# Will this change to a Trainium2 kernel pass its check?

The kernel runs 3 model parts in a row (qformer, siglip, santa) on the 8 cores of one Trainium2 chip. It is written with Tile and Bass and kept as a source tree under src/, which a build step joins into one file. The check builds it, runs it in the instruction-level simulator with the race detector on, and compares the outputs with a reference. The source before the change passes.

## The change

~~~diff
--- a/src/common/order.py
+++ b/src/common/order.py
@@ -1,7 +1,7 @@
 from contextlib import contextmanager
 ENGINES = ("pe", "act", "dve", "pool")
 RING = 8
-LEAVE = 2400
+LEAVE = 2000
 VECTORS = 3
 class Lines:
     def __init__(self, tc):
@@ -29,6 +29,14 @@
     def op(self, engine, after, call, *args, **kwargs):
         self.wait(engine, *after)
         return self.mark(engine, call(*args, **kwargs))
+    def early(self, engine, *tensors):
+        for tensor in tensors:
+            spot = tensor[(slice(0, 1),) * len(tensor.shape)]
+            if engine == "act":
+                zeros, copy = self.kit.consts.zeros, self.kit.ACT.Copy
+                self.keep([self.op("act", (), self.kit.act.activation, spot, zeros[0:1, 0:1], copy)], zeros)
+            else:
+                self.op(engine, (), self.engines[engine].memset, spot, 0.0)
     def gate(self, *marks, delay=0):
         self.wait("pool", *marks)
         lines = self.kit.lines
--- a/src/qformer/layer.py
+++ b/src/qformer/layer.py
@@ -116,7 +116,7 @@
         s.keep(scored[2:], plan.cq_b, plan.ck_b)
         s.rest(*plan.cp, *plan.soft.tensors, kit.consts.eye)
         s.rest(plan.x1T, plan.w_cq, plan.cols_a, plan.v_2, plan.w_cv, plan.memT)
-    stream.batch("w_down", gate, flight=3)
+    stream.batch("w_up", gate)
     wires.swap("values", source.swap(plan, "values"))
 def cross_attention(kit, plan, wires):
     with section(kit, "cross_attention") as s:
@@ -161,14 +161,14 @@
         s.rest(pack.cols, plan.cols_c, *plan.stats.tensors, consts.eye, consts.power, consts.eye4, consts.ones, consts.ones4)
         s.banks([hid[5]], 2)
         pace(s, 9, 5)
-    stream.batch("w_o a of siglip")
     wires.post("parts", [scatter(plan.parts[:, :], plan.part[:, :], "R (S r) n -> S (R r) n")])
 def hand_over(kit, plan, wires, stream):
     consts = kit.consts
-    stream.batch("w_o b of siglip", kit.lines.opened + 1)
+    stream.batch("w_o a of siglip", kit.lines.opened + 1)
     with section(kit, "fold") as s:
         s.gate(delay=LEAVE)
         preload(s, kit.ACT.Exp)
+        s.early("dve", plan.stats.tensors[0], plan.rows, plan.y0, plan.wide, plan.xn0T)
         summed, rows = fold.rows(s, plan, (5, 6))
         s.keep(summed[1:], plan.parts)
         pace(s, 15, 1)
--- a/src/qformer/loads.py
+++ b/src/qformer/loads.py
@@ -1,4 +1,4 @@
-from src.common.stream import by_blocks, row
+from src.common.stream import by_blocks, by_rows, row
 from src.qformer import config as c
 def early_vectors(kit, plan):
     ins = kit.ins
@@ -10,15 +10,11 @@
     yield "x", plan.xs, [(plan.xs[:, :, :], ins["qformer_x"].rearrange("(i p) n -> p i n", p=128))]
     yield from (load(by_blocks, name) for name in ("w_k", "w_q", "w_v"))
     yield "w_o", plan.w_o, mix_rows(plan.w_o, ins["qformer_w_o"])
-    yield load(by_blocks, "mem")
-    yield load(by_blocks, "w_ck")
-    yield load(by_blocks, "w_cv")
-    yield load(by_blocks, "w_cq")
+    yield from (load(by_blocks, name) for name in ("mem", "w_ck", "w_cv", "w_cq"))
     yield "w_co", plan.w_co, mix_rows(plan.w_co, ins["qformer_w_co"])
     up = ins["qformer_w_up"].rearrange("(p k) n -> p k n", p=128)
     yield "w_up", plan.w_up, [(plan.w_up[:, k, :], up[:, k, :]) for k in range(c.TILES)]
-    down = ins["qformer_w_down"].rearrange("(k p) n -> p k n", p=128)
-    yield "w_down", plan.w_down, [(plan.w_down[:, k : k + 2, :], down[:, k : k + 2, :]) for k in range(0, c.TILES, 2)]
+    yield load(by_rows, "w_down")
 def late_vectors(kit, plan, pack):
     ins = kit.ins
     yield from pack.load_flat("b_up", ins["qformer_b_up"])
--- a/src/santa/layer.py
+++ b/src/santa/layer.py
@@ -12,6 +12,9 @@
     return gate
 def columns(kit, plan, wires, pack, received):
     with section(kit, "santa_project") as s:
+        for engine in ("act", "dve"):
+            s.early(engine, plan.hT)
+        s.early("dve", plan.sent)
         joined = project.join(s, plan, 6)
         project.start(s, plan)
         pace(s, 7, 3)
@@ -28,6 +31,8 @@
     stream.batch("w_o of santa", kit.lines.opened + 1)
     with section(kit, "santa_attention") as s:
         s.gate(delay=LEAVE)
+        s.early("act", plan.k_row)
+        s.early("dve", plan.q)
         attention.start_scores(s, plan)
         turned = attention.turn_keys(s, plan, range(6), (0, 1, 7, 2, 3, 4))
         keys = [attention.keep_keys(s, plan, turned[n::2], engine)[-1] for n, engine in enumerate(("act", "dve"))]
@@ -45,10 +50,11 @@
     wires.post("mix", [gather(plan.all_mix[:, :, :], plan.mix[:, :], ROWS)])
 def finish(kit, plan, wires, x):
     with section(kit, "santa_close") as s:
+        s.early("dve", plan.y2)
         warm(s, 2, 2)
         close.residual(s, plan, x)
         touch(s, 2, plan.w_o[:, 15, :])
-        pace(s, 8, 2)
+        pace(s, 9, 2)
         done = close.project(s, plan)
         s.keep([done], plan.y2)
         s.banks([done], 1, 2)
--- a/src/santa/loads.py
+++ b/src/santa/loads.py
@@ -7,9 +7,9 @@
     yield "w_kv of santa", plan.w_kv, [*zip(spots, tiles)]
     yield "w_q of santa", plan.w, [(plan.w[:, :, 0 : c.COLS], ins["santa_w_q"].rearrange("(k p) n -> p k n", p=128))]
     k, v = (ins[f"santa_{name}_past"][:, 0, :, :] for name in "kv")
-    yield "k of santa", plan.k, [(plan.k[:, :, :, :], k.rearrange("(m i) (p j) e -> (i p) m j e", i=2, j=5))]
     pairs, rest = v[:, 0:256, :].rearrange("b (p j) e -> p b j e", j=2), v[:, 256:320, :].rearrange("b s e -> s b e")
     yield "v of santa", plan.v, [(plan.v[:, :, 0:2, :], pairs), (plan.v[0:64, :, 2, :], rest)]
+    yield "k of santa", plan.k, [(plan.k[:, :, :, :], k.rearrange("(m i) (p j) e -> (i p) m j e", i=2, j=5))]
     yield by_rows("w_o of santa", plan.w_o, ins["santa_w_o"])
 def late_vectors(kit, pack):
     for name in ("g_a", "b_a"):
--- a/src/siglip/fold.py
+++ b/src/siglip/fold.py
@@ -3,19 +3,23 @@
 from src.common.norm import finish_statistics, turn_once
 from src.siglip import config as c
 TWICE = 896
+CHUNKS = row_chunks.cuts(3)
 def rows(s, plan, banks):
+    kit, st = s.kit, plan.stats.view(7, 16).st
     summed = row_chunks.fold(s, banks, plan.parts)
-    return summed, row_chunks.evacuate(s, ("act", "dve", "act"), banks, plan.y1, summed, rows=32)
+    edge, out, n = TWICE - CHUNKS[2].start, [], 3
+    for i, bank in enumerate(banks):
+        chunk, after = row_chunks.region(kit, bank, 16), [summed[i]]
+        for piece in ([chunk] if i < 2 else [chunk[:, :edge], chunk[:, edge:]]):
+            seen = s.op("dve", after, kit.dve.bn_stats, st[:, 6 * n : 6 * n + 6], piece)
+            n += 1
+        out.append(copy(s, "act", plan.y1[:, CHUNKS[i]], row_chunks.region(kit, bank, 32), [seen]))
+    return summed, s.op("dve", [seen], kit.dve.tensor_copy, st[:, 0:18], st[:, 18:36]), out
 def widen(s, plan):
     copy(s, "pool", plan.y1_wide[:, : c.DIM], plan.y1[0:16, :])
     return copy(s, "pool", plan.y1_wide[:, c.DIM :], plan.y1[0:16, :TWICE])
-def hand_over(s, plan, bank, eps, rows):
-    kit, stats = s.kit, plan.stats.view(5, 16)
-    st, cuts = stats.st, (0, 448, TWICE, c.DIM)
-    for i in range(3):
-        entry, chunk = st[:, 12 + 6 * i : 18 + 6 * i], plan.y1[0:16, cuts[i] : cuts[i + 1]]
-        seen = s.op("dve", rows[: i + 2], kit.dve.bn_stats, entry, chunk)
-    again = s.op("dve", [seen], kit.dve.tensor_copy, st[:, 0:12], st[:, 12:24])
-    root = finish_statistics(s, stats, eps, again)
-    return turn_once(s, stats, root, plan.wide[:, :], plan.y1[0:16, :], bank, plan.xn3T)
+def hand_over(s, plan, bank, eps, seen, rows):
+    root = finish_statistics(s, plan.stats.view(7, 16), eps, seen)
+    s.wait("dve", *rows)
+    return turn_once(s, plan.stats.view(7, 16), root, plan.wide[:, :], plan.y1[0:16, :], bank, plan.xn3T)
 
--- a/src/siglip/layer.py
+++ b/src/siglip/layer.py
@@ -7,6 +7,8 @@
 from src.siglip import config as c
 def attend(kit, plan, wires, received):
     with section(kit, "siglip_attention") as s:
+        for engine in ("act", "dve"):
+            s.early(engine, plan.hT)
         pace(s, 11, 0)
         arrived = attention.arrive(s, plan, received)
         q_out, k_out, v_done, scored = attention.project(s, plan, arrived)
@@ -27,7 +29,7 @@
     wires.post("mix3", [scatter(plan.all_a[:, :, :], plan.mix_a[:, :, :], "R p S n -> S p R n"), thin])
 def feed_forward(kit, plan, wires, stream, all_y0):
     rows, sums, banks = (5, 6, 7), (3, 4, 2), (6, 7, 0, 1, 5)
-    stream.batch("w_q of santa", kit.lines.opened + 1)
+    stream.batch("v of santa", kit.lines.opened + 1)
     with section(kit, "siglip_feed_forward") as s:
         s.gate(delay=LEAVE)
         preload(s, kit.ACT.Gelu_apprx_tanh)
@@ -59,12 +61,14 @@
     stream.batch("k of santa", gate)
     with section(kit, "siglip_fold") as s:
         preload(s, kit.ACT.Exp)
+        s.early("act", plan.y1)
+        s.early("dve", plan.stats.tensors[0], plan.wide, plan.xn3T)
         weights = project.turn_kv(s, next_plan, 6)
         pace(s, 8, 0)
-        summed, rows = fold.rows(s, plan, (3, 4, 2))
+        summed, seen, rows = fold.rows(s, plan, (3, 4, 2))
         s.keep(summed[2:], plan.parts)
-        pace(s, 10, 1)
-        done = fold.hand_over(s, plan, 5, after.EPS, rows)
+        pace(s, 9, 1)
+        done = fold.hand_over(s, plan, 5, after.EPS, seen, rows)
         s.keep([done], plan.xn3T)
         s.keep(rows, plan.y1)
         s.banks(rows, 3, 2, 4)
@@ -73,9 +77,7 @@
         s.rest(plan.y1, plan.wide, next_plan.w_kv, *plan.stats.tensors[:4])
         s.rest(kit.consts.fold, kit.consts.eye, kit.consts.power)
     wires.post("xn3", [gather(plan.all_xn3T[:, :, :], plan.xn3T[:, :], "R p n -> S p R n")])
-    stream.batch("v of santa", kit.lines.opened + 1)
     with section(kit, "siglip_widen") as s:
-        s.gate(delay=LEAVE)
         s.keep([fold.widen(s, plan)], plan.y1_wide, plan.y1)
     wires.post("cols3", [scatter(plan.x2_cols[:, :], plan.y1_wide[:, :], "R r (S n) -> S (R r) n")])
 def rows_out(kit, plan, wires):
--- a/src/siglip/plan.py
+++ b/src/siglip/plan.py
@@ -38,8 +38,8 @@
         self.b_o, self.b_down = lay("vec", vectors, at).values()
         at += 2 * 2 * c.DIM
         self.soft = Soft(kit, "ss", "vec", at, 128, 4)
-        self.stats = Stats(kit, "sn", "vec", at + Soft.size(4), 128, 6)
-        self.end = at + Soft.size(4) + Stats.size(6)
+        self.stats = Stats(kit, "sn", "vec", at + Soft.size(4), 128, 7)
+        self.end = at + Soft.size(4) + Stats.size(7)
     def w_down(self, m):
         tile = self.w_down_a[:, m, :] if m < c.EARLY_DOWN else self.w_down_b[:, m - c.EARLY_DOWN, :]
         return tile[: c.hidden(m), :]
~~~

## Review

The diff adds early to src/common/order.py, which issues one-element memsets or activations through op with no awaited marks, and it lowers LEAVE from 2400 to 2000. Starting from that hunk: what do wait, mark, op, keep, rest and gate in this file actually order, and what does self.engines hold?

~~~text
$ cat -n src/common/order.py | sed -n '1,80p'
1	from contextlib import contextmanager
2	ENGINES = ("pe", "act", "dve", "pool")
3	RING = 8
4	LEAVE = 2400
5	VECTORS = 3
6	class Lines:
7	    def __init__(self, tc):
8	        names = [*ENGINES, *(f"load{k}" for k in range(RING)), *(f"vec{k}" for k in range(VECTORS))]
9	        self.semaphores = {name: tc.alloc_semaphore(name) for name in names}
10	        self.gate, self.opened = tc.alloc_semaphore("gate"), 0
11	def whole(tensor):
12	    return tensor[tuple(slice(None) for _ in tensor.shape)]
13	class Section:
14	    def __init__(self, kit, lines, done):
15	        self.kit, self.lines, self.done = kit, lines, done
16	        self.count, self.reached, self.first, self.fixed = {}, {}, None, {}
17	        self.engines = {"pe": kit.pe, "act": kit.act, "dve": kit.dve, "pool": kit.pool, "sp": kit.sp}
18	    def mark(self, line, ins, by=1):
19	        ins.then_inc(self.lines[line], by)
20	        self.count[line] = self.count.get(line, 0) + by
21	        self.first = self.first or (line, self.count[line])
22	        return line, self.count[line]
23	    def wait(self, engine, *marks):
24	        for mark in marks:
25	            line, n = mark
26	            if self.reached.get((engine, line), 0) < n:
27	                self.engines[engine].wait_ge(self.lines[line], n)
28	                self.reached[engine, line] = n
29	    def op(self, engine, after, call, *args, **kwargs):
30	        self.wait(engine, *after)
31	        return self.mark(engine, call(*args, **kwargs))
32	    def gate(self, *marks, delay=0):
33	        self.wait("pool", *marks)
34	        lines = self.kit.lines
35	        self.kit.pool.nop(**({"cycle_cnt": delay} if delay else {})).then_inc(lines.gate, 1)
36	        lines.opened += 1
37	        return lines.opened
38	    def keep(self, marks, *tensors):
39	        for t in tensors:
40	            if id(t) in self.kit.fixed:
41	                self.fixed[id(t)] = t
42	        for line, n in marks:
43	            more = [whole(t) for t in tensors if id(t) not in self.fixed]
44	            self.done.setdefault((self.lines[line], n), []).extend(more)
45	    def rest(self, *tensors):
46	        self.keep([*self.count.items()], *tensors)
47	    def banks(self, marks, *numbers):
48	        self.keep(marks, *(self.kit.arena.banks[k] for k in numbers))
49	@contextmanager
50	def section(kit, name):
51	    done = {}
52	    with kit.tc.tile_critical(name=name, done=done):
53	        s = Section(kit, kit.lines.semaphores, done)
54	        yield s
55	        s.rest()
56	        if s.fixed:
57	            line, n = s.first
58	            done.setdefault((s.lines[line], n), []).extend(whole(t) for t in s.fixed.values())
~~~

order.py shows that wait emits wait_ge just for given marks, so an early access with no marks has no semaphore wait from this file; keep and rest fill the done map of tile_critical, and keep also records fixed tensors. The diff pairs act and dve earlies on one hT spot, and plan.stats grows to seven slots with st[:, 0:18] copied from 18:36. How does finish_statistics, imported from src/common/norm.py in the fold hunk, read st?

~~~text
$ cat -n src/common/norm.py | sed -n '1,60p'
1	from concourse import mybir
2	from src.common.arena import F32
3	from src.common.matmul import copy, flips
4	ALU = mybir.AluOpType
5	ACT = mybir.ActivationFunctionType
6	class Stats:
7	    def __init__(self, kit, name, zone, at, rows, chunks):
8	        f32 = lambda n: ([rows, n], F32)
9	        sizes = (("st", 6 * chunks), ("mv", 2), ("ve", 1), ("rs", 1), ("nm", 1))
10	        self.tensors = list(kit.line_up(zone, {f"{name}_{k}": f32(n) for k, n in sizes}, at).values())
11	    @staticmethod
12	    def size(chunks):
13	        return (24 * chunks + 31) // 32 * 32 + 128
14	    def view(self, chunks, rows):
15	        st, mv, ve, rs, nm = self.tensors
16	        return View(st[:rows, : 6 * chunks], mv[:rows, :], ve[:rows, :], rs[:rows, :], nm[:rows, :])
17	class View:
18	    def __init__(self, st, mv, ve, rs, nm):
19	        self.st, self.mv, self.ve, self.rs, self.nm = st, mv, ve, rs, nm
20	def statistics(s, stats, chunks, eps, after):
21	    seen = [
22	        s.op("dve", after[i], s.kit.dve.bn_stats, stats.st[:, 6 * i : 6 * i + 6], chunk) for i, chunk in enumerate(chunks)
23	    ]
24	    return finish_statistics(s, stats, eps, seen[-1]), seen
25	def finish_statistics(s, stats, eps, seen):
26	    kit, rows = s.kit, stats.rs.shape[0]
27	    seen = s.op("dve", [seen], kit.dve.bn_aggr, stats.mv, stats.st)
28	    seen = s.op("dve", [seen], kit.dve.tensor_scalar, stats.ve, stats.mv[:, 1:2], eps, None, ALU.add)
29	    root = s.op("pool", [seen], kit.pool.tensor_tensor, stats.rs, stats.ve, kit.consts.power[:rows, :], ALU.pow)
30	    return root
31	def shift(s, stats, root):
32	    return s.op("dve", [root], s.kit.dve.scalar_tensor_tensor, stats.nm, stats.mv[:, 0:1], -1.0, stats.rs, ALU.mult, ALU.mult)
33	def normalize(s, engine, stats, out, in_, after):
34	    kit = s.kit
35	    if engine == "act":
36	        return s.op("act", after, kit.act.activation, out, in_, ACT.Identity, bias=stats.nm, scale=stats.rs)
37	    call = s.engines[engine].tensor_scalar
38	    return s.op(engine, after, call, out, in_, stats.mv[:, 0:1], stats.rs, ALU.subtract, ALU.mult)
39	def turn_once(s, stats, root, normed, part, bank, out, columns=lambda t: slice(t * 128, (t + 1) * 128)):
40	    rows, n = part.shape
41	    tiles, done = n // 128, normalize(s, "dve", stats, normed, part, [root])
42	    turned = s.kit.bf16(bank)[:, : tiles * rows]
43	    moves = [(turned[:, t * rows : (t + 1) * rows], normed[:, columns(t)]) for t in range(tiles)]
44	    return copy(s, "dve", out[:, :], turned, [flips(s, moves, [done])])
~~~

norm.py shows bn_aggr taking the whole st view, seven entries of six for view(7, 16), with normalize and copy in turn_once on dve. The qformer/layer.py hunk puts dve earlies on plan.rows, plan.y0, plan.wide and plan.xn0T ahead of fold.rows(s, plan, (5, 6)). Starting from that fold name: which engine writes plan.rows and plan.y0 in src/qformer/fold.py, and after which marks?

~~~text
$ cat -n src/qformer/fold.py | sed -n '1,40p'
1	from src.common import rows as row_chunks
2	from src.common.norm import finish_statistics, statistics, turn_once
3	from src.qformer import config as c
4	from src.qformer.close import CHUNKS
5	def rows(s, plan, banks):
6	    kit, alu, stats = s.kit, s.kit.ALU, plan.stats.view(2, 32)
7	    chunks = [row_chunks.region(kit, bank, 32) for bank in banks]
8	    marks = row_chunks.fold(s, banks, plan.parts)
9	    root, _ = statistics(s, stats, chunks, c.EPS, [[m] for m in marks])
10	    call, done = kit.dve.scalar_tensor_tensor, []
11	    centred = [
12	        s.op("dve", (), call, plan.rows[:, at], chunks[i], stats.mv[:, 0:1], plan.g_m[:, at], alu.subtract, alu.mult)
13	        for i, at in enumerate(CHUNKS)
14	    ]
15	    for i, at in enumerate(CHUNKS):
16	        after, out, in_ = [centred[i], root], plan.y0[:, at], plan.rows[:, at]
17	        done.append(s.op("dve", after, call, out, in_, stats.rs, plan.b_m[:, at], alu.mult, alu.add))
18	    return marks, done
19	def hand_over(s, plan, bank, eps, columns, rows):
20	    kit, stats = s.kit, plan.stats.view(3, 32)
21	    for i, at in enumerate(CHUNKS):
22	        seen = s.op("dve", [rows[i]], kit.dve.bn_stats, stats.st[:, 6 + 6 * i : 12 + 6 * i], plan.y0[:, at])
23	    again = s.op("dve", [seen], kit.dve.tensor_copy, stats.st[:, 0:6], stats.st[:, 6:12])
24	    root = finish_statistics(s, stats, eps, again)
25	    return turn_once(s, stats, root, plan.wide[:, :], plan.y0[:, :], bank, plan.xn0T, columns)
~~~

The diff places earlies on hT, sent, y2, k_row, q, y1, wide, xn3T, xn0T, rows, y0 and plan.stats.tensors[0]. The question is which lines of src/ write or place hT, sent, k_row and y2, since an act and dve pair on hT is unordered in order.py.

~~~text
$ grep -rnE '\bhT\b|\.sent\b|k_row|\by2\b|plan\.q\b|xn0T|\.y0\b|plan\.rows\b' src
src/schedule.py:50:        siglip.attend(kit, two, wires, one.all_xn0T)
src/qformer/layer.py:176:        s.keep(rows, plan.y0)
src/qformer/layer.py:177:        s.keep([done], plan.xn0T)
src/qformer/layer.py:179:        s.rest(plan.rows, plan.wide, plan.y0, plan.g_m, plan.b_m, *plan.stats.tensors[:4])
src/qformer/layer.py:181:    wires.post("xn0", [gather(plan.all_xn0T[:, :, :], plan.xn0T[:, :], ROWS)])
src/qformer/layer.py:186:    wires.post("y0", [gather(plan.all_y0[:, :, :], plan.y0[:, :], "R (t r) n -> S (R r) t n", t=2)])
src/qformer/plan.py:75:                "xn0T": bf(128, 32 * c.TILES),
src/qformer/plan.py:76:                "all_xn0T": bf(128, 8, 32 * c.TILES),
src/qformer/plan.py:91:            "xn0": [self.all_xn0T[:, :, :]],
src/qformer/fold.py:12:        s.op("dve", (), call, plan.rows[:, at], chunks[i], stats.mv[:, 0:1], plan.g_m[:, at], alu.subtract, alu.mult)
src/qformer/fold.py:16:        after, out, in_ = [centred[i], root], plan.y0[:, at], plan.rows[:, at]
src/qformer/fold.py:22:        seen = s.op("dve", [rows[i]], kit.dve.bn_stats, stats.st[:, 6 + 6 * i : 12 + 6 * i], plan.y0[:, at])
src/qformer/fold.py:25:    return turn_once(s, stats, root, plan.wide[:, :], plan.y0[:, :], bank, plan.xn0T, columns)
src/santa/layer.py:10:        s.keep([s.op("pool", (), kit.pool.memset, plan.q[:, :, :], 0.0)], plan.q)
src/santa/layer.py:21:        s.keep([sent], plan.sent)
src/santa/layer.py:24:        s.rest(received, plan.hT, plan.w, plan.b, pack.cols)
src/santa/layer.py:26:    wires.post("qkv", [scatter(plan.received[:, :, :], plan.sent[:, :], "R (S b) n -> S b R n")])
src/santa/layer.py:43:        s.rest(plan.received, plan.q, plan.k, plan.k_row, plan.kT, plan.v, plan.p, plan.pT, plan.own, plan.far)
src/santa/layer.py:53:        s.keep([done], plan.y2)
src/santa/layer.py:56:    wires.to_first("y2", lambda rank: [(plan.all_y2[:, rank, :], plan.y2[:, :])])
src/santa/close.py:12:    return copy(s, "dve", plan.y2[:, :], out, [done])
src/santa/project.py:16:        out = plan.hT[:, t, :].rearrange("p (R r) -> p R r", r=16)
src/santa/project.py:23:    pairs = [(plan.hT[:, t, :], plan.w[:, t, :]) for t in range(c.TILES)]
src/santa/project.py:25:    return copy(s, "dve", plan.sent[:, :], out, [done])
src/santa/plan.py:13:            **lay("kv", {"t_hT": bf(128, c.TILES, c.ROWS), "t_q": bf(128, c.BLOCK, 32), "k_row": bf(c.BLOCK, 128)}),
src/santa/plan.py:39:            "y2": [self.all_y2[:, :, :]],
src/santa/attention.py:24:    row = copy(s, "act", plan.k_row[:, :].rearrange("p (R n) -> p R n", R=8), part(0))
src/santa/attention.py:31:    key = flips(s, [(turned, plan.k_row[:, :])], [row])
src/santa/attention.py:34:        q_out = copy(s, "dve", plan.q[:, i::2, 16 * i : 16 * i + 16], by_pair[:, i, :, :], [flipped], scale=c.SCALE)
src/santa/attention.py:46:        marks.append(chain(s, out, [(plan.q[:, b, :], plan.kT[:, b, :]) for b in (2 * m, 2 * m + 1)], start=False))
src/siglip/layer.py:23:        s.rest(plan.hT, plan.w_q, plan.w_k, plan.w_v, plan.q, plan.k, plan.v, plan.p, plan.pT)
src/siglip/plan.py:18:                    "hT": bf(128, c.TILES, c.POSITIONS),
src/siglip/attention.py:10:        out = plan.hT[:, t, :].rearrange("p (t R r) -> p t R r", t=2, r=16)
src/siglip/attention.py:17:    pairs = lambda w, h: [(w[:, t, head(h)], plan.hT[:, t, :]) for t in range(c.TILES)]
src/siglip/attention.py:23:        q_out = add_col(s, "dve", plan.q[:, h, :], at, pack.col("b_q", h, DIMS), [q_done], c.SCALE)
src/siglip/attention.py:28:    rows = lambda i: [(plan.hT[:, t, i * 128 : (i + 1) * 128], plan.w_v[:, t, :]) for t in range(c.TILES)]
src/siglip/attention.py:36:        out, q = s.kit.f32(bank)[:, 0:256], plan.q[:, h, i * 128 : (i + 1) * 128]
~~~

qformer/fold.py shows rows and y0 written on dve, with the first bn_stats awaiting a pe mark alone and following the early memset of st[0:1, 0:1] on the same engine. So this is open: does the race detector order two writes of one engine by program order, and two writes of one value by act and dve at all?

~~~text
$ grep -rnE '[Rr]ace.{0,60}(engine|order|write|detect)|(same engine|program order|in order).{0,100}(race|semaphore|overlap|write|pipelin|complet)|tile_critical.{0,60}(first|wait|semaphore|early)' docs
(library or docs, not printed)
~~~

The grep shows siglip/attention.py:10 and santa/project.py:16 slicing plan.hT for writing. The two hT earlies by act and dve hit the same spot: how do the real writers in src/siglip/attention.py divide hT between engines, and what marks do they wait for before overwriting that spot?

~~~text
$ cat -n src/siglip/attention.py | sed -n '1,34p'
1	from src.common.matmul import add_col, affine_col, chain, copy, flips, warm
2	from src.common.softmax import expo, inverse, peak, share
3	from src.siglip import config as c
4	DIMS = slice(0, c.HEAD)
5	UNITS = [(h, i) for h in range(c.HEADS) for i in range(2)]
6	def arrive(s, plan, received):
7	    grouped = received[:, :, :].rearrange("p R (k t r) -> p k t R r", k=c.ONCE_TILES, t=2)
8	    marks = []
9	    for t in range(c.TILES):
10	        out = plan.hT[:, t, :].rearrange("p (t R r) -> p t R r", t=2, r=16)
11	        cols = plan.pack.col("g_a", t), plan.pack.col("b_a", t)
12	        marks.append(affine_col(s, ("dve", "act")[t % 2], out, grouped[:, t % c.ONCE_TILES, :, :, :], *cols))
13	    return marks
14	def project(s, plan, arrived):
15	    kit, pack = s.kit, plan.pack
16	    head = lambda h: slice(h * c.HEAD, (h + 1) * c.HEAD)
17	    pairs = lambda w, h: [(w[:, t, head(h)], plan.hT[:, t, :]) for t in range(c.TILES)]
18	    q, k, v = kit.f32(1)[DIMS, :], [kit.f32(b)[DIMS, 0:256] for b in (2, 4)], kit.f32(3)
19	    for h in range(c.HEADS):
20	        q_done = chain(s, q[:, h * 256 : (h + 1) * 256], pairs(plan.w_q, h), each=None if h else arrived)
21	    for h in range(c.HEADS):
22	        at = q[:, h * 256 : (h + 1) * 256]
23	        q_out = add_col(s, "dve", plan.q[:, h, :], at, pack.col("b_q", h, DIMS), [q_done], c.SCALE)
24	    k_out = []
25	    for h, engine in enumerate(("act", "dve")):
26	        done = chain(s, k[h], pairs(plan.w_k, h))
27	        k_out.append(add_col(s, engine, plan.k[:, h, :], k[h], pack.col("b_k", h, DIMS), [done]))
28	    rows = lambda i: [(plan.hT[:, t, i * 128 : (i + 1) * 128], plan.w_v[:, t, :]) for t in range(c.TILES)]
29	    chain(s, v[:, 0 : c.COLS], rows(0))
30	    scored = score(s, plan, q_out, k_out)
31	    v_done = chain(s, v[:, c.COLS : 2 * c.COLS], rows(1))
32	    return q_out, k_out, v_done, scored
33	def score(s, plan, q_out, k_out):
34	    units = []
~~~

siglip/attention.py lines 10 to 12 give tile 0 of hT to dve and tile 1 to act, so the act early and the dve affine_col both write the spot of tile 0 with no awaited mark between. The docs grep pointed to programming-models/02-tile.md lines 118 to 170 on sections. Does a section with a done map add waits inside its body?

~~~text
$ cat -n docs/trainium-docs/programming-models/02-tile.md | sed -n '116,176p'
(library or docs, not printed)
~~~

The docs grep also pointed to engines/02-vector-engine.md lines 333 to 354, on unwaited pairs of vector instructions. Does the vector engine order a memset and a later overlapping write of bn_stats or affine_col on dve without a wait?

~~~text
$ cat -n docs/trainium-docs/engines/02-vector-engine.md | sed -n '322,358p'
(library or docs, not printed)
~~~

02-tile.md shows that Tile adds no waits between instructions of a body, even on one engine, and that the kernel must order them. The write rule stays open: does the race detector in the library report write-after-write, same engine or across engines?

~~~text
$ grep -rnE 'write.after.write|\bWAW\b|WriteAfterWrite|[Rr]ace ?[Dd]etector.{0,120}(write|same.engine|in.order|orders)|class .*Race' lib/concourse
(library or docs, not printed)
~~~

The same-engine and cross-engine write rules may sit in the docs as well; order.py line 23's wait and norm.py line 22 put no dve wait between an early memset and a bn_stats write. Which lines of docs speak of write-after-write or of what the detector flags between compute instructions?

~~~text
$ grep -rnE '[Ww]rite-after-write|\bWAW\b|race detector (flags|reports|checks|orders|treats|does|sees|counts|knows)|detect_race|race_detect' docs
(library or docs, not printed)
~~~

The grep gave no write-after-write rule. Do the stub lines of lib/concourse/race_detector.pyi state which pairs of accesses count as a race, and whether one engine's program order or equal written values excuse a pair such as the two earlies on hT?

~~~text
$ cat -n lib/concourse/race_detector.pyi | sed -n '100,175p'
(library or docs, not printed)
~~~

siglip/attention.py line 12 calls affine_col, which it imports at line 1 from src.common.matmul, with no marks shown in the call. Does affine_col wait on anything by default, so that the dve write of tile 0 of hT comes after the act early?

~~~text
$ cat -n src/common/matmul.py | sed -n '1,75p'
1	from concourse import mybir
2	ALU = mybir.AluOpType
3	ACT = mybir.ActivationFunctionType
4	def chain(s, out, pairs, after=(), start=True, stop=True, each=None):
5	    s.wait("pe", *after)
6	    last = len(pairs) - 1
7	    for i, (lhs_t, rhs) in enumerate(pairs):
8	        if each:
9	            s.wait("pe", each[i])
10	        ins = s.kit.pe.matmul(out, lhs_t, rhs, start=start and i == 0, stop=stop and i == last)
11	    return s.mark("pe", ins)
12	def flips(s, moves, after=(), base=0):
13	    s.wait("pe", *after)
14	    for out, in_ in moves:
15	        rows = slice(base, base + in_.shape[0])
16	        ins = s.kit.pe.transpose(out, in_, s.kit.consts.eye[rows, rows])
17	    return s.mark("pe", ins)
18	def columns(s, bank, pieces, out):
19	    kit = s.kit
20	    for col, first, row in pieces:
21	        spot = kit.f32(bank)[first : first + row.shape[1], col : col + 1]
22	        ins = kit.pe.matmul(spot, row, kit.consts.ones[:, 0:1], start=True, stop=True)
23	    made = s.mark("pe", ins)
24	    return lambda engine: copy(s, engine, out[:, :], kit.f32(bank)[:, : out.shape[1]], [made])
25	def add_col(s, engine, out, in_, col, after=(), scale=None):
26	    if engine == "act":
27	        return s.op("act", after, s.kit.act.activation, out, in_, ACT.Identity, bias=col)
28	    call = s.engines[engine].tensor_scalar
29	    if scale is None:
30	        return s.op(engine, after, call, out, in_, col, None, ALU.add)
31	    return s.op(engine, after, call, out, in_, col, scale, ALU.add, ALU.mult)
32	def preload(s, func, after=()):
33	    consts = s.kit.consts
34	    mark = s.op("act", after, s.kit.act.activation, consts.spill[:, :], consts.zeros[:, 0:1], func)
35	    s.keep([mark], consts.spill)
36	    if s.kit.fixed:
37	        s.keep([mark], consts.zeros)
38	    return mark
39	def warm(s, n, bank):
40	    zeros = s.kit.consts.zeros
41	    for _ in range(n):
42	        ins = s.kit.pe.matmul(s.kit.f32(bank), zeros[:, :128], zeros[:, :], start=True, stop=True)
43	    mark = s.mark("pe", ins)
44	    s.keep([mark], zeros)
45	    return mark
46	def touch(s, bank, weights):
47	    zeros, n = s.kit.consts.zeros, weights.shape[1]
48	    return chain(s, s.kit.f32(bank)[:, :n], [(zeros[:, :128], weights)])
49	PAUSE = 300
50	def pace(s, rounds, bank):
51	    kit, zeros = s.kit, s.kit.consts.zeros
52	    if s.count.get("pe"):
53	        s.wait("pe", ("pe", s.count["pe"]))
54	    kit.pe.nop(cycle_cnt=1)
55	    for k in range(rounds):
56	        ins = kit.pe.matmul(kit.f32(bank), zeros[:, :128], zeros[:, :], start=True, stop=True)
57	        if k < rounds - 1:
58	            kit.pe.nop(cycle_cnt=PAUSE)
59	    paced = s.mark("pe", ins)
60	    s.banks([paced], bank)
61	    s.keep([paced], zeros)
62	    return paced
63	def affine_col(s, engine, out, in_, gain, bias, after=()):
64	    if engine == "act":
65	        return s.op("act", after, s.kit.act.activation, out, in_, ACT.Identity, bias=bias, scale=gain)
66	    return s.op(engine, after, s.engines[engine].tensor_scalar, out, in_, gain, bias, ALU.mult, ALU.add)
67	def copy(s, engine, out, in_, after=(), scale=None):
68	    if scale is not None and engine != "act":
69	        return s.op(engine, after, s.engines[engine].tensor_scalar, out, in_, scale, None, ALU.mult)
70	    if engine == "act":
71	        return s.op("act", after, s.kit.act.activation, out, in_, ACT.Copy, scale=1.0 if scale is None else scale)
72	    return s.op(engine, after, s.engines[engine].tensor_copy, out, in_)
~~~

The RaceDetector stub lines did not state which pairs of accesses race. matmul.py lines 63 to 66 show that affine_col passes an empty after to op, so tile 0 of hT gets no wait from there. The question now is whether the check reports the unordered act and dve writes of hT[0, 0, 0], or another fault such as a slot cycle from the reordered batches, which stays unread.

## Verdict

1. The change adds early writes, moves several load batches, removes the gate of siglip_widen, and rewrites the siglip fold statistics.
2. Before it, siglip/attention.py lines 9 to 12 gave tile 0 of hT to dve and tile 1 to act, on separate bytes, with PE waiting for each mark at matmul.py line 9.
3. Now siglip_attention runs early on act and then on dve over hT[0:1, 0:1, 0:1]. Both calls pass an empty after to op, and order.py lines 23 to 31 emit a wait just for given marks. The dve affine_col of tile 0 covers that element too and has no marks (matmul.py line 66). 02-tile.md says that Tile adds no waits between the instructions of a section body. The act zero is therefore unordered with both dve writes and could even land last. This risk weighs most and likely comes out as a race. santa_project adds the same pair; its writer's engine was not read.
4. In qformer/layer.py the early memset of st is followed by a bn_stats on dve that awaits a pe mark alone (norm.py line 22). Whether the detector excuses one engine's writes was not found.
5. The siglip statistics are ordered: the tensor_copy of st waits for seen, and the added wait on rows precedes normalize.
6. Open: slot cycles from the moved batches, the removed gate, the larger Stats placement, and the rank of zeros[0:1, 0:1] against hT's spot.

Forecast: data race.

## The check

~~~text
tile_stack_qformer_siglip_santa.py: 40 modules, 1899 lines
E   concourse.bass_interp.WorkerRaceCondition: Worker process crashed during simulation: 1 (exit code 1), 2 (exit code 1), 3 (exit code 1), 4 (exit code 1), 5 (exit code 1), 6 (exit code 1), 7 (exit code 1), 8 (exit code 1)
E   Worker 1 raised bass_rust.RaceCondition: Single-core race (core 0)
E   WRITE(timed_kernel/qn_st_180) without proper synchronization with prior op WRITE(timed_kernel/qn_st_180) which is DVE instruction #78, but this WRITE is only synchronized with DVE instructions through #77.
E   Prior Instruction I-1637 : DVE Memset wait:S[pe]>=126 out=[dt.float32@timed_kernel/qn_st_180_set:[[18, 1], [1, 1]]] mode=Const constant=0  update:S[dve]++1 layer=timed_kernel
E   Current Instruction I-1645 : DVE BNStats wait:S[pe]>=127 out=[dt.float32@timed_kernel/qn_st_180_set:[[18, 32], [1, 6]]] in=[dt.float32@bank45_set+512:[[1024, 32], [1, 384]]]  update:S[dve]++1 layer=timed_kernel
E   Prior WRITE AP: PhysicalAccessPattern(ap=[[18, 1], [1, 1]], offset=0, dtype=dt.float32, dynamic_ap_info=None, memref='timed_kernel/qn_st_180', memsetref='timed_kernel/qn_st_180_set', shape_register=None, bass_ap=None)
E   Current WRITE AP: PhysicalAccessPattern(ap=[[18, 32], [1, 6]], offset=0, dtype=dt.float32, dynamic_ap_info=None, memref='timed_kernel/qn_st_180', memsetref='timed_kernel/qn_st_180_set', shape_register=None, bass_ap=None)
E   Shadow view of prior WRITE:909
E   Shadow view of current WRITE:928
E   Prior Instruction Traceback:
E     File "test_sim_stack_qformer_siglip_santa.py", line 1161, in test_tile_stack_qformer_siglip_santa
E       _rtest()
E     File "test_sim_stack_qformer_siglip_santa.py", line 867, in test_tile_stack_qformer_siglip_santa
E       _ret = tile_stack_qformer_siglip_santa_kernel(tc, ins, outs)
E     File "src/main.py:6, in tile_stack_qformer_siglip_santa_kernel
E       schedule__run(tc, ins, outs)
E     File "src/schedule.py:46, in schedule__run
E       qformer_layer__hand_over(kit, one, wires, stream)
E     File "src/qformer/layer.py:171, in qformer_layer__hand_over
E       s.early("dve", plan.stats.tensors[0], plan.rows, plan.y0, plan.wide, plan.xn0T)
E     File "src/common/order.py:39, in early
E       self.op(engine, (), self.engines[engine].memset, spot, 0.0)
E     File "src/common/order.py:31, in op
E       return self.mark(engine, call(*args, **kwargs))
E   Current Instruction Traceback:
E     File "test_sim_stack_qformer_siglip_santa.py", line 1161, in test_tile_stack_qformer_siglip_santa
E       _rtest()
E     File "test_sim_stack_qformer_siglip_santa.py", line 867, in test_tile_stack_qformer_siglip_santa
E       _ret = tile_stack_qformer_siglip_santa_kernel(tc, ins, outs)
E     File "src/main.py:6, in tile_stack_qformer_siglip_santa_kernel
E       schedule__run(tc, ins, outs)
E     File "src/schedule.py:46, in schedule__run
E       qformer_layer__hand_over(kit, one, wires, stream)
E     File "src/qformer/layer.py:172, in qformer_layer__hand_over
E       summed, rows = qformer_fold__rows(s, plan, (5, 6))
E     File "src/qformer/fold.py:9, in qformer_fold__rows
E       root, _ = common_norm__statistics(s, stats, chunks, qformer_config__EPS, [[m] for m in marks])
E     File "src/common/norm.py:22, in common_norm__statistics
E       s.op("dve", after[i], s.kit.dve.bn_stats, stats.st[:, 6 * i : 6 * i + 6], chunk) for i, chunk in enumerate(chunks)
E     File "src/common/order.py:31, in op
E       return self.mark(engine, call(*args, **kwargs))
E   caused by RuntimeError: in instruction I-1645: OpDebugInfo(OpDebugInfoData { op_name: None, tensorizer_id: None, filename: Some("tile_stack_qformer_siglip_santa.py"), lineno: Some(218), bass_funcname: Some("common_order__Section.op"), kernel_name: Some("test_tile_stack_qformer_siglip_santa:timed_kernel"), 
E   (The other workers' errors are in this exception's `raised`, and on stderr.)
1 failed
~~~

## Finding the cause

The check names an unordered pair on dve: the early memset of qn_st, instruction 78, and the bn_stats, synchronized with dve only through 77, so this pair on one engine did need a wait. The same early also pairs act and dve on hT. Following src/santa/project.py:16 from the earlier grep: which engine writes which tile of hT in santa, and after what?

~~~text
$ cat -n src/santa/project.py | sed -n '1,30p'
1	from src.common.matmul import affine_col, chain, copy, flips
2	from src.santa import config as c
3	def start(s, plan):
4	    out, n = s.kit.f32(2)[: c.ROWS, : c.COLS + 2 * c.THIN], c.ROWS
5	    s.op("pe", (), s.kit.pe.matmul, out, s.kit.consts.ones[:, :n], plan.b[:, :], start=True, stop=False)
6	def turn_kv(s, plan, bank):
7	    spots = s.kit.bf16(bank)[:, : 2 * c.THIN * c.TILES].rearrange("p (n i) -> p n i", n=c.THIN)
8	    return flips(s, [(spots[:, n, :], plan.w_kv[:, n :: c.THIN]) for n in range(c.THIN)])
9	def join(s, plan, bank):
10	    turned = s.kit.bf16(bank)[:, : 2 * c.THIN * c.TILES].rearrange("p (n i k) -> p k i n", i=2, k=c.TILES)
11	    return copy(s, "dve", plan.w[:, :, c.COLS :].rearrange("p k (i n) -> p k i n", i=2), turned)
12	def arrive(s, plan, pack, received):
13	    grouped = received[:, 0:6, :].rearrange("p R (k r) -> p k R r", k=c.ONCE_TILES)
14	    marks = []
15	    for t in range(c.TILES):
16	        out = plan.hT[:, t, :].rearrange("p (R r) -> p R r", r=16)
17	        cols = pack.col("g_a of santa", t), pack.col("b_a of santa", t)
18	        engine = ("dve", "act")[t % 2 and t != 13]
19	        marks.append(affine_col(s, engine, out, grouped[:, t % c.ONCE_TILES, :, :], *cols))
20	    return marks
21	def project(s, plan, arrived):
22	    out = s.kit.f32(2)[: c.ROWS, : c.COLS + 2 * c.THIN]
23	    pairs = [(plan.hT[:, t, :], plan.w[:, t, :]) for t in range(c.TILES)]
24	    done = chain(s, out, pairs, start=False, each=arrived)
25	    return copy(s, "dve", plan.sent[:, :], out, [done])
~~~

The check's message leaves the act and dve pair on hT open. In src/common/order.py as changed, how does early stand in the file, and is the mark that op returns dropped there?

~~~text
$ cat -n src/common/order.py | sed -n '18,50p'
18	    def mark(self, line, ins, by=1):
19	        ins.then_inc(self.lines[line], by)
20	        self.count[line] = self.count.get(line, 0) + by
21	        self.first = self.first or (line, self.count[line])
22	        return line, self.count[line]
23	    def wait(self, engine, *marks):
24	        for mark in marks:
25	            line, n = mark
26	            if self.reached.get((engine, line), 0) < n:
27	                self.engines[engine].wait_ge(self.lines[line], n)
28	                self.reached[engine, line] = n
29	    def op(self, engine, after, call, *args, **kwargs):
30	        self.wait(engine, *after)
31	        return self.mark(engine, call(*args, **kwargs))
32	    def early(self, engine, *tensors):
33	        for tensor in tensors:
34	            spot = tensor[(slice(0, 1),) * len(tensor.shape)]
35	            if engine == "act":
36	                zeros, copy = self.kit.consts.zeros, self.kit.ACT.Copy
37	                self.keep([self.op("act", (), self.kit.act.activation, spot, zeros[0:1, 0:1], copy)], zeros)
38	            else:
39	                self.op(engine, (), self.engines[engine].memset, spot, 0.0)
40	    def gate(self, *marks, delay=0):
41	        self.wait("pool", *marks)
42	        lines = self.kit.lines
43	        self.kit.pool.nop(**({"cycle_cnt": delay} if delay else {})).then_inc(lines.gate, 1)
44	        lines.opened += 1
45	        return lines.opened
46	    def keep(self, marks, *tensors):
47	        for t in tensors:
48	            if id(t) in self.kit.fixed:
49	                self.fixed[id(t)] = t
50	        for line, n in marks:
~~~

The missing wait may concern each place that calls early, since early itself awaits none of its marks. Which lines of src/ call early, on which engine and tiles?

~~~text
$ grep -rnE '\.early\(' src
src/qformer/layer.py:171:        s.early("dve", plan.stats.tensors[0], plan.rows, plan.y0, plan.wide, plan.xn0T)
src/santa/layer.py:16:            s.early(engine, plan.hT)
src/santa/layer.py:17:        s.early("dve", plan.sent)
src/santa/layer.py:34:        s.early("act", plan.k_row)
src/santa/layer.py:35:        s.early("dve", plan.q)
src/santa/layer.py:53:        s.early("dve", plan.y2)
src/siglip/layer.py:11:            s.early(engine, plan.hT)
src/siglip/layer.py:64:        s.early("act", plan.y1)
src/siglip/layer.py:65:        s.early("dve", plan.stats.tensors[0], plan.wide, plan.xn3T)
~~~

The check's message leaves open whether other early tiles have writers on a second engine. In the santa attention lines that the earlier grep named, does anything besides act write k_row, or anything besides dve write q, after the earlies of santa_attention?

~~~text
$ cat -n src/santa/attention.py | sed -n '14,50p'
14	    marks = []
15	    for m, bank, done in turned:
16	        for i in range(2):
17	            out = plan.kT[:, 2 * m + i, : c.PAST].rearrange("p (n j) -> p n j", j=5)
18	            mark = copy(s, engine, out, bank[:, i, :, :], [done])
19	        marks.append(mark)
20	    return marks
21	def spread(s, plan):
22	    kit, thin = s.kit, c.THIN
23	    part = lambda at: plan.received[:, :, c.COLS + at : c.COLS + at + thin]
24	    row = copy(s, "act", plan.k_row[:, :].rearrange("p (R n) -> p R n", R=8), part(0))
25	    values = part(thin).unsqueeze(1).to_broadcast([c.BLOCK, c.BLOCK, 8, thin])
26	    v_out = copy(s, "act", plan.v[NEW, :, 2, :].rearrange("p b (R n) -> p b R n", R=8), values)
27	    heads = kit.bf16(3)[:, : c.HEADS * c.BLOCK]
28	    own = [plan.received[:, g // 2, g % 2 * 128 : g % 2 * 128 + 128] for g in range(c.HEADS)]
29	    flipped = flips(s, [(heads[:, g * c.BLOCK : (g + 1) * c.BLOCK], query) for g, query in enumerate(own)])
30	    turned = kit.bf16(4)[:, : c.BLOCK]
31	    key = flips(s, [(turned, plan.k_row[:, :])], [row])
32	    by_pair = heads.rearrange("p (g m i) -> p i m g", g=c.HEADS, i=2)
33	    for i in range(2):
34	        q_out = copy(s, "dve", plan.q[:, i::2, 16 * i : 16 * i + 16], by_pair[:, i, :, :], [flipped], scale=c.SCALE)
35	    k_out = copy(s, "dve", plan.kT[:, :, c.PAST :], turned.unsqueeze(1).to_broadcast([128, c.BLOCK, c.BLOCK]), [key])
36	    return q_out, k_out, v_out
37	def regions(kit):
38	    return [kit.f32((5, 6)[m // 4])[m % 4 * 32 : m % 4 * 32 + 32, : c.KEYS] for m in range(6)]
39	def start_scores(s, plan):
40	    for m, out in enumerate(regions(s.kit)):
41	        chain(s, out, [(plan.own[:, :], plan.far[:, m, :])], stop=False)
42	def scores(s, plan, spread_marks):
43	    kit, marks = s.kit, []
44	    s.wait("pe", *spread_marks)
45	    for m, out in enumerate(regions(kit)):
46	        marks.append(chain(s, out, [(plan.q[:, b, :], plan.kT[:, b, :]) for b in (2 * m, 2 * m + 1)], start=False))
47	    return marks[3], marks[5]
48	def attend(s, plan, scored, values):
49	    kit, soft = s.kit, plan.soft
50	    turned = kit.bf16(7)[:, : 3 * 192].rearrange("p (j n) -> p j n", j=3)
~~~

Line 18 of santa/project.py gives tile 0 of hT to dve and tile 1 to act, as siglip does; order.py lines 37 and 39 drop or merely keep the marks of early, and attention.py writes k_row on act and q on dve in spread. The question is whether a wait on the engine's own early marks, with separate hT tiles per engine, clears the race.

The message names two unordered dve writes to qn_st: the Memset at early in src/common/order.py, called from qformer/layer.py line 171, and the BNStats at norm.py line 22. The bn_stats waits for pe >= 127 and is known to follow dve instructions through 77, while the memset is number 78. The added early calls op at order.py line 39 and discards its mark, so nothing makes dve wait for its own memset before this bn_stats, and program order on dve did not order this pair for the detector. The act and dve earlies at siglip/layer.py line 11 and santa/layer.py line 16 have the same missing order on one hT element across engines: tile 0 belongs to dve and tile 1 to act in both arrive functions, so an early by act on tile 0 has no wait against dve.

~~~diff
--- a/src/common/order.py
+++ b/src/common/order.py
@@ -37,6 +37,7 @@
                 self.keep([self.op("act", (), self.kit.act.activation, spot, zeros[0:1, 0:1], copy)], zeros)
             else:
                 self.op(engine, (), self.engines[engine].memset, spot, 0.0)
+        self.wait(engine, (engine, self.count[engine]))
     def gate(self, *marks, delay=0):
         self.wait("pool", *marks)
         lines = self.kit.lines
--- a/src/santa/layer.py
+++ b/src/santa/layer.py
@@ -12,8 +12,8 @@
     return gate
 def columns(kit, plan, wires, pack, received):
     with section(kit, "santa_project") as s:
-        for engine in ("act", "dve"):
-            s.early(engine, plan.hT)
+        for t, engine in enumerate(("dve", "act")):
+            s.early(engine, plan.hT[:, t : t + 1, :])
         s.early("dve", plan.sent)
         joined = project.join(s, plan, 6)
         project.start(s, plan)
--- a/src/siglip/layer.py
+++ b/src/siglip/layer.py
@@ -7,8 +7,8 @@
 from src.siglip import config as c
 def attend(kit, plan, wires, received):
     with section(kit, "siglip_attention") as s:
-        for engine in ("act", "dve"):
-            s.early(engine, plan.hT)
+        for t, engine in enumerate(("dve", "act")):
+            s.early(engine, plan.hT[:, t : t + 1, :])
         pace(s, 11, 0)
         arrived = attention.arrive(s, plan, received)
         q_out, k_out, v_done, scored = attention.project(s, plan, arrived)
~~~

The race on qn_st should go away, since dve now waits for its early memsets before bn_stats, and each hT early touches a tile that its own engine later writes. The kernel likely passes; a fault from the moved batches or the removed gate remains possible, as those lines were not read.

~~~text
tile_stack_qformer_siglip_santa.py: 40 modules, 1900 lines
Relative error of output 0 in the simulator: 4.840e-03
Relative error of output 1 in the simulator: 5.902e-03
Relative error of output 2 in the simulator: 6.664e-03
1 passed
~~~

The fix was run again with one part left out at a time (lines of the changed kernel):
- src/common/order.py:40: needed; without it: E   concourse.bass_interp.WorkerRaceCondition: Worker process crashed during simulation: 1 (exit code 1), 2 (exit code 1), 4 (exit code 1), 5 (exit code 1), 6 (exit code 1), 7 (exit code 1), 8 (exit c
- src/santa/layer.py:15: needed; without it: E   concourse.bass_interp.WorkerRaceCondition: Worker process crashed during simulation: 1 (exit code 1), 2 (exit code 1), 3 (exit code 1), 4 (exit code 1), 5 (exit code 1), 7 (exit code 1), 8 (exit c
- src/siglip/layer.py:10: needed; without it: E   concourse.bass_interp.WorkerRaceCondition: Worker process crashed during simulation: 1 (exit code 1), 2 (exit code 1), 3 (exit code 1), 4 (exit code 1), 5 (exit code 1), 6 (exit code 1), 7 (exit c

## Why

As first added, early awaited none of its own marks. In src/qformer/layer.py its dve memset of qn_st was DVE instruction #78, and the overlapping bn_stats at src/common/norm.py:22 was synchronized with dve only through #77; the first run raised RaceCondition on this pair. In siglip_attention and santa_project, act and dve earlies also shared one element of tile 0 of hT. With the wait in early and a separate hT tile per engine the check passed. Leaving out the wait, or either hT part with the wait kept, gave WorkerRaceCondition again; those shortened messages name no tile, so which accesses they reported stays open.

In these runs an unawaited early dve memset raced with a later overlapping dve write, while the version held in which each engine waited for its own early writes and made those on hT only in a tile that it later wrote itself.

Read before the verdict: src/common/order.py:1-80, src/common/norm.py:1-60, src/qformer/fold.py:1-40, src/siglip/attention.py:1-34, docs/trainium-docs/programming-models/02-tile.md:116-176, docs/trainium-docs/engines/02-vector-engine.md:322-358, lib/concourse/race_detector.pyi:100-175, src/common/matmul.py:1-75.
